# Will this change to a Trainium2 kernel pass its check?

The kernel runs 3 model parts in a row (persimmon, moonl, qwen317) on the 8 cores of one Trainium2 chip. It is written with Tile and Bass and kept as a source tree under src/, which a build step joins into one file. The check builds it, runs it in the instruction-level simulator with the race detector on, and compares the outputs with a reference. The source before the change passes.

## The change

~~~diff
--- a/src/schedule.py
+++ b/src/schedule.py
@@ -19,16 +19,19 @@
 from src.qwen317 import plan as q_plan
 from src.qwen317 import prepare as q_prepare
 from src.qwen317 import project as q_project
-def persimmon_projections(job):
+def numbered(m, name, numbers):
+    return [getattr(m, f"{name}{i}") for i in numbers]
+def sender(job):
+    return lambda tile: getattr(job.mem, f"send{tile % 3}")
+def persimmon_opening(job):
     with job.section():
         projected, job.own_rows = p_opening.projections(job, p_plan.VECTORS + m_plan.VECTORS + q_plan.VECTORS)
         m_plan.load_projections(job, [projected])
-def persimmon_block(job):
-    m, x = job.mem, job.exchange
-    received = [getattr(m, f"recv{i}") for i in range(6)]
+def persimmon_attention_up(job):
+    m, x = job.mem, job.exchange
+    received = numbered(m, "recv", range(6))
     with x.block([*(r[:] for r in received), m.gathered0[:], m.gathered1[:]], sends=8):
-        attention = p_attention.begin(job)
-        steps = attention.tiles(range(6), lambda t: getattr(m, f"send{t % 3}"))
+        steps = p_attention.begin(job).tiles(range(6), sender(job))
         for t in range(6):
             with job.section():
                 _, rows, copies = next(steps)
@@ -38,8 +41,7 @@
                 with job.section():
                     p_middle.norm_rows(job, 0, job.own_rows[0])
                 x.gather(m.gathered0[:], m.flipped0[:])
-        for _ in steps:
-            raise AssertionError("attention has steps left")
+        assert next(steps, None) is None
         up = p_mlp.Up(job)
         with job.section():
             up.blocks(0, range(0, 4))
@@ -52,104 +54,128 @@
             m_plan.load_gate_up(job, [raised])
             m_plan.load_attention(job, [raised])
             m_attention.silence_copy(job)
+    job.up_ready = up.ready
+def enter_moonl(job, half):
+    m = job.mem
+    rows = getattr(m, f"rows{half}")
+    with job.section():
+        ready = p_tail.rows_out(job, half, m.ring(6, 7))[-1:]
+        job.tail_marks[half] = ready
+        own_x = rows[: m_config.rows(half), : m_config.WIDTH]
+        own, flipped = m_enter.norm_flip(job, half, own_x, "moonl_g_a", (m.banks[4], m.banks[5]), ready)
+        job.result([own], flipped)
+    job.exchange.gather(getattr(m, f"tokens{half}")[:], own[:])
+    return own, flipped
+def latent_moonl(job, half, own, flipped):
+    m = job.mem
+    with job.section():
+        job.touch(own)
+        lat, mark = m_enter.latent(job, half, own, flipped, m.banks[6], m.banks[7])
+        job.result([lat], [mark])
+    job.exchange.gather(getattr(m, f"latent{half}")[:], lat[:])
+def persimmon_down_moonl_entry(job):
+    m, x = job.mem, job.exchange
+    received = numbered(m, "recv", range(6))
+    gathers = [m.tokens0, m.tokens1, m.latent0, m.latent1]
+    job.tail_marks, job.normed2_read, job.latn_read = [None, None], None, None
+    with x.block([*(r[:] for r in received), *(g[:] for g in gathers)], sends=10):
+        banks = m.ring(0, 1, 2, 3)
+        for t in range(6):
+            rows = sender(job)(t)
+            with job.section():
+                copies, lowered = p_mlp.down(job, t, rows, banks, (job.up_ready, *job.wdn_marks))
+                job.result([rows], copies)
+            x.scatter(received[t][:], rows[:])
+            if t == 3:
+                entered = enter_moonl(job, 0)
+            if t == 4:
+                latent_moonl(job, 0, *entered)
+        projection = m_project.Projection(job)
+        with job.section():
+            m_plan.load_down(job, [lowered])
+            q_plan.load_keys(job, [lowered])
+            m_project.turn_tables(job, m.banks[4], [lowered])
+            job.result([m.tokens0], [projection.queries(0)])
+        entered = enter_moonl(job, 1)
+        with job.section():
+            job.result([m.latent0], projection.keys_values(0))
+        latent_moonl(job, 1, *entered)
+    return projection
+def moonl_attention(job, projection):
+    m, x = job.mem, job.exchange
+    received = numbered(m, "recv", range(5))
+    narrow = lambda t: t[:, : m_config.WIDTH]
+    attention = m_attention.begin(job, projection.marks)
+    with x.block([r[:] for r in received[:3]], sends=3):
+        steps = attention.tiles(m_config.HALVES[0], sender(job))
+        for t in m_config.HALVES[0]:
+            with job.section():
+                _, rows, copies = next(steps)
+                job.result([rows], copies)
+            x.scatter(narrow(received[t]), narrow(rows))
+        assert next(steps, None) is None
+    with job.section():
+        read = projection.queries(1)
+        full, moved = projection.keys_values(1)
+        job.result([m.tokens1, m.latent1], [read, full, moved])
+        q_plan.load_weights(job, [full])
+        q_plan.load_small(job, [full])
+        q_prepare.tables(job)
     y0 = [job.nc.dram_tensor(f"y0_rows{half}", [8, 48, 2048], BF16) for half in range(2)]
-    with x.block([*(r[:] for r in received), *(y[:, :, :] for y in y0)], sends=8):
-        banks, job.tail_marks = m.ring(0, 1, 2, 3), []
-        for t in range(6):
-            rows = getattr(m, f"send{t % 3}")
-            with job.section():
-                copies, lowered = p_mlp.down(job, t, rows, banks, (up.ready, *job.wdn_marks))
-                job.result([rows], copies)
-            x.scatter(received[t][:], rows[:])
-            if t in (4, 5):
-                half = t - 4
+    buffers = [*(r[:] for r in received[3:]), m.tokens0[:], m.tokens1[:], *(y[:, :, :] for y in y0)]
+    with x.block(buffers, sends=6):
+        steps = attention.tiles(m_config.HALVES[1], sender(job))
+        for t in m_config.HALVES[1]:
+            with job.section():
+                _, rows, copies = next(steps)
+                job.result([rows], copies)
+            x.scatter(narrow(received[t]), narrow(rows))
+            if t == 3:
                 with job.section():
-                    job.tail_marks.append(p_tail.rows_out(job, half, m.ring(6, 7))[-1:])
-                    if half:
-                        m_plan.load_down(job, [lowered])
-                        q_plan.load_keys(job, [lowered])
-                        q_plan.load_small(job, [lowered])
-                        m_project.turn_tables(job, m.banks[4], [lowered])
-                        q_prepare.tables(job)
-                        job.key_marks = [None] * 8
-                        q_prepare.flip_keys(job, range(16), m.ring(4, 5))
-                x.gather_rows(y0[half][:, :, :], getattr(m, f"rows{half}")[:])
-    for half in range(2):
-        p_tail.store(job, half, y0[half])
-def moonl_block(job):
-    m, x = job.mem, job.exchange
-    tokens, latents = [m.tokens0, m.tokens1], [m.latent0, m.latent1]
-    job.normed2_read = job.latn_read = None
-    flips = (m.banks[4], m.banks[5])
-    with x.block([t[:] for t in tokens + latents], sends=4):
+                    own = m_middle.norm_rows(job, 0, m.ring(7, 4), (m.banks[4], m.banks[5]))
+                x.gather(m.tokens0[:], own[:])
+        assert next(steps, None) is None
+        with job.section():
+            own = m_middle.norm_rows(job, 1, m.ring(7, 4), (m.banks[4], m.banks[5]))
+        x.gather(m.tokens1[:], own[:])
+        with job.section():
+            q_prepare.clear(job, [attention.read])
+            job.key_marks = [None] * 8
+            q_prepare.flip_keys(job, range(16), m.ring(0, 1, 2, 3))
+        gate_up = m_mlp.GateUp(job)
+        job.act.preload_act_table_set("silu_and_others")
         for half in range(2):
-            rows = getattr(m, f"rows{half}")[: m_config.rows(half), : m_config.WIDTH]
-            with job.section():
-                own, flipped = m_enter.norm_flip(job, half, rows, "moonl_g_a", flips, job.tail_marks[half])
-                job.touch(getattr(m, f"rows{half}"))
-                job.result([own], flipped)
-            x.gather(tokens[half][:], own[:])
-            with job.section():
-                job.touch(own)
-                lat, mark = m_enter.latent(job, half, own, flipped, m.banks[6], m.banks[7])
-                job.result([lat], [mark])
-            x.gather(latents[half][:], lat[:])
-        with job.section():
-            projection = m_project.Projection(job)
-            for half in range(2):
-                read = projection.queries(half)
-                full, moved = projection.keys_values(half)
-                job.result([tokens[half], latents[half]], [read, full, moved])
-            job.projected = full
-    received = [getattr(m, f"recv{i}") for i in range(6)]
-    with x.block([*(r[:] for r in received[:5]), *(t[:] for t in tokens)], sends=7):
-        attention = m_attention.begin(job, projection.marks)
-        steps = attention.tiles(range(5), lambda t: getattr(m, f"send{t % 3}"))
-        for t in range(5):
-            with job.section():
-                if t == 0:
-                    q_plan.load_weights(job, [job.projected])
-                _, rows, copies = next(steps)
-                job.result([rows], copies)
-            x.scatter(received[t][:, : m_config.WIDTH], rows[:, : m_config.WIDTH])
-            if t >= 3:
-                with job.section():
-                    own = m_middle.norm_rows(job, t - 3, m.ring(7, 4), flips)
-                x.gather(tokens[t - 3][:], own[:])
-        for _ in steps:
-            raise AssertionError("attention has steps left")
-        job.act.preload_act_table_set("silu_and_others")
-        gate_up = m_mlp.GateUp(job)
-        for half in range(2):
-            with job.section():
-                if half == 0:
-                    q_prepare.clear(job, [attention.read])
+            with job.section():
                 full = gate_up.blocks(half, range(m_config.HIDDEN_BLOCKS))
-                job.result([tokens[half]], [full])
-        job.gated = full
+                job.result([getattr(m, f"tokens{half}")], [full])
+            x.gather_rows(y0[half][:, :, :], getattr(m, f"rows{half}")[:])
+    with job.section():
+        q_plan.load_values(job, [full])
+    return gate_up, y0
+def moonl_down(job, gate_up):
+    m, x = job.mem, job.exchange
+    received = numbered(m, "recv", range(6))
+    narrow = lambda t: t[:, : m_config.WIDTH]
     y1 = [job.nc.dram_tensor(f"y1_rows{half}", [8, m_config.rows(half), m_config.WIDTH], BF16) for half in range(2)]
-    outs = [*(r[:] for r in received[:5]), received[5][:, : m_config.WIDTH], *(y[:, :, :] for y in y1)]
-    with x.block(outs, sends=8):
+    buffers = [*(r[:] for r in received[:5]), narrow(received[5]), *(y[:, :, :] for y in y1)]
+    with x.block(buffers, sends=8):
         banks = m.ring(0, 1, 2, 3)
         for t in (3, 4, 0, 1, 2):
-            rows = getattr(m, f"send{t % 3}")
-            with job.section():
-                if t == 3:
-                    q_plan.load_values(job, [job.gated])
+            rows = sender(job)(t)
+            with job.section():
                 copies, _ = m_mlp.down(job, t, rows, banks, gate_up.ready)
                 job.result([rows], copies)
-            x.scatter(received[t][:, : m_config.WIDTH], rows[:, : m_config.WIDTH])
-            if t in (4, 2):
-                half = 1 if t == 4 else 0
+            x.scatter(narrow(received[t]), narrow(rows))
+            if t in (1, 2):
+                half = 1 if t == 1 else 0
                 own = getattr(m, f"rows{half}")
                 with job.section():
                     m_tail.rows_out(job, half, m.ring(6, 7))
                 if half:
-                    x.stack_rows(received[5][:, : m_config.WIDTH], own[16:32, : m_config.WIDTH])
+                    x.stack_rows(narrow(received[5]), own[16:32, : m_config.WIDTH])
                 x.gather_rows(y1[half][:, :, :], own[: m_config.rows(half), : m_config.WIDTH])
-    for half in range(2):
-        m_tail.store(job, half, y1[half])
-def qwen317_block(job):
+    return y1
+def qwen317(job):
     m, x = job.mem, job.exchange
     banks, flip_bank = m.ring(0, 1, 2, 3), m.banks[4]
     with x.block([m.recv0[:]], sends=1):
@@ -172,8 +198,14 @@
     m_plan.place(job.mem)
     q_plan.place(job.mem)
     with job.tc.manual_schedule():
-        persimmon_projections(job)
-        persimmon_block(job)
-        moonl_block(job)
-        qwen317_block(job)
+        persimmon_opening(job)
+        persimmon_attention_up(job)
+        projection = persimmon_down_moonl_entry(job)
+        gate_up, y0 = moonl_attention(job, projection)
+        y1 = moonl_down(job, gate_up)
+        for half in range(2):
+            p_tail.store(job, half, y0[half])
+        qwen317(job)
+        for half in range(2):
+            m_tail.store(job, half, y1[half])
 
~~~

## Review

The diff moves the Moonl entry, whose calls are m_enter.norm_flip and m_enter.latent, into the Persimmon down block, and it moves the gathers into tokens and latent tiles with it. Where are tokens, latent, normed, rows, send, recv and gathered tiles placed in memory, and which files use those names?

~~~text
$ grep -rnE '(tokens|latent|rows|recv|send|gathered|flipped|normed2?|latn|wdn)[0-9{]*[^ ]*"|tail_marks|normed2_read|latn_read|wdn_marks|up_ready|place\(' src
src/qwen317/plan.py:10:def place(mem):
src/moonl/tail.py:6:    out, res = getattr(m, f"rows{half}"), getattr(m, f"res2{half}")
src/moonl/tail.py:7:    received = [getattr(m, f"recv{t}")[:, :WIDTH] for t in HALVES[half]]
src/moonl/tail.py:10:    job.result([out, *(getattr(m, f"recv{t}") for t in HALVES[half])], [*marks, read])
src/moonl/mlp.py:13:        tokens, tiles = getattr(m, f"tokens{half}"), HALVES[half]
src/moonl/project.py:42:        tokens, tiles = getattr(m, f"tokens{half}"), HALVES[half]
src/moonl/project.py:75:        latent, tiles = getattr(m, f"latent{half}"), HALVES[half]
src/moonl/plan.py:15:def place(mem):
src/moonl/plan.py:17:    put("tokens0", (128, 8, 12, 48), BF16, 0, (5, 9))
src/moonl/plan.py:18:    put("tokens1", (128, 8, 12, 32), BF16, 9216, (5, 9))
src/moonl/plan.py:19:    put("latent0", (128, 8, 4, 48), BF16, 15360, (5, 7))
src/moonl/plan.py:20:    put("latent1", (128, 8, 4, 32), BF16, 18432, (5, 7))
src/moonl/plan.py:28:    put("wdn2", (128, 4, 1536), BF16, 139264, (7, 10))
src/moonl/plan.py:34:    attend.place(mem, "m_", 173056, (8, 8))
src/moonl/plan.py:39:    put("normed2", (48, 1536), BF16, 130048, (7, 10))
src/moonl/plan.py:41:    put("latn", (48, 512), BF16, 133120, (7, 7))
src/moonl/enter.py:12:    hold(job.act, *wait, job.normed2_read)
src/moonl/enter.py:17:    marks, job.normed2_read = flip_rows(job, normed, n, BLOCKS, banks, out, gain, None, (ready,))
src/moonl/enter.py:27:    hold(act, full, job.latn_read)
src/moonl/enter.py:45:    job.latn_read = job.P.tick(last)
src/moonl/enter.py:46:    hold(act, job.latn_read)
src/moonl/attention.py:24:    def mix_place(self, head):
src/moonl/middle.py:7:    x, res = getattr(m, f"rows{half}"), getattr(m, f"res2{half}")
src/moonl/middle.py:8:    received = [getattr(m, f"recv{t}")[:, :WIDTH] for t in HALVES[half]]
src/moonl/middle.py:10:    hold(job.dve, *job.tail_marks[half])
src/moonl/middle.py:13:    job.result([out, *(getattr(m, f"recv{t}") for t in HALVES[half])], [*flipped, read])
src/schedule.py:28:    received = [getattr(m, f"recv{i}") for i in range(6)]
src/schedule.py:55:    y0 = [job.nc.dram_tensor(f"y0_rows{half}", [8, 48, 2048], BF16) for half in range(2)]
src/schedule.py:57:        banks, job.tail_marks = m.ring(0, 1, 2, 3), []
src/schedule.py:61:                copies, lowered = p_mlp.down(job, t, rows, banks, (up.ready, *job.wdn_marks))
src/schedule.py:67:                    job.tail_marks.append(p_tail.rows_out(job, half, m.ring(6, 7))[-1:])
src/schedule.py:76:                x.gather_rows(y0[half][:, :, :], getattr(m, f"rows{half}")[:])
src/schedule.py:82:    job.normed2_read = job.latn_read = None
src/schedule.py:86:            rows = getattr(m, f"rows{half}")[: m_config.rows(half), : m_config.WIDTH]
src/schedule.py:88:                own, flipped = m_enter.norm_flip(job, half, rows, "moonl_g_a", flips, job.tail_marks[half])
src/schedule.py:89:                job.touch(getattr(m, f"rows{half}"))
src/schedule.py:104:    received = [getattr(m, f"recv{i}") for i in range(6)]
src/schedule.py:130:    y1 = [job.nc.dram_tensor(f"y1_rows{half}", [8, m_config.rows(half), m_config.WIDTH], BF16) for half in range(2)]
src/schedule.py:144:                own = getattr(m, f"rows{half}")
src/schedule.py:171:    p_plan.place(job.mem)
(77 lines in all)
~~~

The grep answered in part: tokens0, tokens1, latent0, latent1, wdn2, normed2 and latn are placed in src/moonl/plan.py with byte offsets and pairs such as (5, 9); the send, recv, rows and gathered placements were not shown. What else does src/moonl/plan.py place, at which offsets, and which loads does it start on which marks?

~~~text
$ cat -n src/moonl/plan.py | sed -n '1,80p'
1	import concourse.bass as bass
2	import numpy as np
3	from src.common import attend
4	from src.common.arena import BF16, F32
5	EIGHT, FOUR = ("core_a", "core_b", "hbm"), ("core_a", "core_b")
6	SHARDS = {
7	    "moonl_w_q": (None, FOUR),
8	    "moonl_w_lift": (None, FOUR),
9	    "moonl_w_o": (FOUR, None),
10	    "moonl_w_gate": (None, EIGHT),
11	    "moonl_w_up": (None, EIGHT),
12	    "moonl_w_down": (EIGHT, None),
13	}
14	VECTORS = [f"moonl_{n}" for n in ("g_a", "g_c", "g_m")]
15	def place(mem):
16	    put = mem.place
17	    put("tokens0", (128, 8, 12, 48), BF16, 0, (5, 9))
18	    put("tokens1", (128, 8, 12, 32), BF16, 9216, (5, 9))
19	    put("latent0", (128, 8, 4, 48), BF16, 15360, (5, 7))
20	    put("latent1", (128, 8, 4, 32), BF16, 18432, (5, 7))
21	    put("v2", (128, 5, 256), BF16, 20480, (7, 8))
22	    put("krT", (128, 5, 128), BF16, 23040, (7, 8))
23	    put("wq2", (128, 12, 384), BF16, 49152, (1, 7))
24	    put("wkv", (128, 12, 448), BF16, 58368, (1, 7))
25	    put("wlift", (128, 3, 512), BF16, 69120, (1, 7))
26	    put("wgu", (128, 12, 1024), BF16, 73728, (5, 9))
27	    put("wo2", (128, 2, 1536), BF16, 98304, (5, 8))
28	    put("wdn2", (128, 4, 1536), BF16, 139264, (7, 10))
29	    put("qnT", (128, 2, 5, 128), BF16, 151552, (7, 8))
30	    put("knT", (128, 2, 5, 128), BF16, 154112, (7, 8))
31	    put("hid2T", (128, 4, 5, 128), BF16, 151552, (9, 10))
32	    put("res20", (48, 1536), F32, 156672, (8, 11))
33	    put("res21", (32, 1536), F32, 164864, (8, 11))
34	    attend.place(mem, "m_", 173056, (8, 8))
35	    put("own0", (128, 12, 48), BF16, 193536, (5, 10))
36	    put("ownlat0", (128, 4, 48), BF16, 194688, (5, 10))
37	    put("own1", (128, 12, 32), BF16, 195072, (5, 10))
38	    put("ownlat1", (128, 4, 32), BF16, 195840, (5, 10))
39	    put("normed2", (48, 1536), BF16, 130048, (7, 10))
40	    put("lat32", (48, 128), F32, 104448, (5, 7))
41	    put("latn", (48, 512), BF16, 133120, (7, 7))
42	    put("room3", (128, 8), F32, 210816, (5, 11))
43	    put("own_angles", (48, 2, 2, 32), BF16, 210848, (1, 7))
44	    put("angles2", (128, 2, 5, 32), BF16, 211104, (1, 7))
45	    put("odd_flag", (128, 1), F32, 211744, (0, 8))
46	    put("qrT", (128, 5, 128), BF16, 122880, (7, 8))
47	    put("wide_angles", (128, 5, 128), BF16, 176896, (7, 7))
48	    put("latp", (128, 3, 5, 128), BF16, 173056, (7, 7))
49	    put("qt", (128, 384), F32, 135424, (7, 7))
50	    put("qx", (128, 384), F32, 136960, (7, 7))
51	    put("qraw", (128, 384), BF16, 138496, (7, 7))
52	    for i in range(2):
53	        put(f"turn2_{i}", (128, 5, 128), F32, 124160 + 2560 * i, (7, 7))
54	        put(f"silu{i}", (128, 384), F32, 134144 + 1536 * i, (9, 9))
55	def load_projections(job, after):
56	    m, ins, load = job.mem, job.ins, job.stream.load
57	    job.touch(m.wq2, m.wkv, m.wlift, m.angles2, m.own_angles, m.odd_flag)
58	    odd = job.rank % 2
59	    by_block = lambda name: ins[f"moonl_{name}"].rearrange("(k p) c -> p k c", p=128)
60	    job.wkv_mark = load(m.wkv[:], by_block("w_kv"), after)
61	    job.wq2_marks = []
62	    for h in range(2):
63	        for first, width, at in ((0, 128, 128 * h), (128, 64, 256 + 64 * h)):
64	            src = by_block("w_q")[:, :, bass.ds(odd * 192 + (192 * h + first), width)]
65	            job.wq2_marks.append(load(m.wq2[:, :, at : at + width], src, after))
66	    job.wlift_mark = load(m.wlift[:], by_block("w_lift")[:, :, bass.ds(odd * 256, 512)], after)
67	    job.angle2_marks = []
68	    for j, n in enumerate(("cos", "sin")):
69	        src = ins[f"moonl_{n}"]
70	        job.angle2_marks.append(load(m.angles2[:, j], src.rearrange("(t p) c -> p t c", p=128)))
71	        for t in range(5):
72	            half, at = t // 3, 16 * (t % 3)
73	            own = src[bass.ds(job.rank * 16 + 128 * t, 16), :]
74	            job.angle2_marks.append(load(m.own_angles[at : at + 16, half, j, :], own))
75	    flags = job.nc.inline_tensor(np.repeat(np.array([[1.0], [0.0]], np.float32), 128, axis=1), name="odd_flags")
76	    job.flag_mark = load(m.odd_flag[:], flags[bass.ds(odd, 1), :].rearrange("o p -> p o"))
77	def load_attention(job, after):
78	    m, odd = job.mem, job.rank % 2
79	    job.touch(m.wo2)
80	    wo = job.ins["moonl_w_o"][bass.ds(odd * 128, 256), :].rearrange("(k p) c -> p k c", p=128)
~~~

Lines 39 to 41 put normed2 at 130048 and latn at 133120 with first phase 7, and lat32 at 104448 from phase 5; the changed code would write them while the Persimmon down block of the diff is running. Which tiles does src/persimmon/plan.py, imported as p_plan in src/schedule.py, hold over those bytes, and over what phases?

~~~text
$ cat -n src/persimmon/plan.py | sed -n '1,75p'
1	import concourse.bass as bass
2	from src.common import attend
3	from src.common.arena import BF16, F32
4	EIGHT = ("core_a", "core_b", "hbm")
5	SHARDS = {
6	    **{f"persimmon_w_{n}": (None, EIGHT) for n in ("q", "k", "v", "up")},
7	    **{f"persimmon_b_{n}": (EIGHT,) for n in ("q", "k", "v", "up")},
8	    **{f"persimmon_w_{n}": (EIGHT, None) for n in ("o", "down")},
9	}
10	VECTORS = [f"persimmon_{n}" for n in ("g_m", "b_m", "b_up")]
11	def place(mem):
12	    put = mem.place
13	    put("x", (128, 6, 2048), BF16, 0, (0, 0))
14	    put("gathered0", (128, 8, 16, 48), BF16, 0, (1, 4))
15	    put("gathered1", (128, 8, 16, 48), BF16, 12288, (1, 4))
16	    put("hT", (128, 16, 768), BF16, 24576, (0, 0))
17	    for i in range(6):
18	        put(f"recv{i}", (128, 2048), BF16, 24576 + 4096 * i, (1, 11))
19	    put("wqkv", (128, 3, 16, 256), BF16, 49152, (0, 0))
20	    put("wup", (128, 16, 1024), BF16, 73728, (0, 4))
21	    put("wdn", (128, 8, 2048), BF16, 106496, (0, 6))
22	    put("wo", (128, 2, 2048), BF16, 139264, (0, 2))
23	    put("qkT", (128, 4, 768), BF16, 147456, (0, 2))
24	    put("v", (128, 6, 256), BF16, 153600, (0, 2))
25	    put("hidT", (128, 8, 6, 128), BF16, 139264, (3, 6))
26	    for i in range(2):
27	        put(f"qk{i}", (128, 8, 64), F32, 156672 + 2048 * i, (0, 0))
28	        put(f"turned{i}", (128, 8, 64), F32, 160768 + 2048 * i, (0, 0))
29	        put(f"squares{i}", (128, 8, 64), F32, 164864 + 2048 * i, (0, 0))
30	        put(f"crossed{i}", (128, 8, 32), F32, 168960 + 1024 * i, (0, 0))
31	        put(f"qkr{i}", (128, 512), BF16, 171008 + 1024 * i, (0, 0))
32	        put(f"qk_sums{i}", (128, 16), F32, 173056 + 64 * i, (0, 0))
33	    put("turn_a", (128, 6, 2, 64), F32, 173184, (0, 0))
34	    put("turn_b", (128, 6, 2, 32), F32, 176256, (0, 0))
35	    put("angles", (128, 2, 6, 16), BF16, 177792, (0, 0))
36	    put("head_gain", (128, 2, 64), F32, 183744, (0, 0))
37	    put("small_rows", (1, 896), BF16, 184256, (0, 0))
38	    put("norm_cols16", (128, 2, 16), BF16, 179968, (0, 0))
39	    put("norm_cols", (128, 2, 16), F32, 180032, (0, 0))
40	    put("qkv_bias", (128, 768), BF16, 178432, (0, 0))
41	    put("table32", (128, 560), F32, 181248, (0, 0))
42	    put("vec_rows", (128, 128), BF16, 183488, (0, 0))
43	    put("res0", (48, 2048), F32, 156672, (1, 7))
44	    put("res1", (48, 2048), F32, 164864, (1, 7))
45	    for i in range(2):
46	        put(f"relu{i}", (128, 384), F32, 151552 + 1536 * i, (3, 4))
47	    attend.place(mem, "p_", 173056, (1, 2))
48	    for i in range(3):
49	        put(f"send{i}", (128, 2048), BF16, 181248 + 4096 * i, (1, 11))
50	    put("flipped0", (128, 16, 48), BF16, 193536, (1, 4))
51	    put("flipped1", (128, 16, 48), BF16, 195072, (1, 4))
52	    put("rows0", (48, 2048), BF16, 196608, (1, 11))
53	    put("rows1", (48, 2048), BF16, 200704, (1, 11))
54	    put("table16", (128, 560), BF16, 204800, (0, 11))
55	    put("vec_cols", (128, 128), F32, 205920, (0, 11))
56	    put("bias_rows", (33, 2048), BF16, 206432, (0, 7))
57	    put("ones", (33, 128), BF16, 211776, (0, 7))
58	    put("room", (128, 32), F32, 210528, (0, 11))
59	    put("room2", (128, 32), F32, 210656, (0, 11))
60	    put("eps", (128, 2), F32, 210784, (0, 11))
61	def load_inputs(job):
62	    m, ins, load = job.mem, job.ins, job.stream.load
63	    job.touch(m.wqkv, m.angles, m.norm_cols16)
64	    x = ins["persimmon_x"]
65	    tile = lambda t: load(m.x[:, t, :], x[128 * t : 128 * t + 128, :])
66	    job.x_marks = [tile(0)]
67	    cols = [load(m.norm_cols16[:, j, :], ins[f"persimmon_{n}"].rearrange("(p k) -> p k", k=16)) for j, n in enumerate(("g_a", "b_a"))]
68	    job.x_marks += [tile(1), tile(2)]
69	    job.norm_cols_marks, job.wqkv_marks = cols, [[] for _ in range(4)]
70	    for part in range(4):
71	        for j, n in enumerate("qkv"):
72	            w = ins[f"persimmon_w_{n}"].rearrange("(p k) c -> p k c", k=16)
73	            ks = slice(4 * part, 4 * part + 4)
74	            job.wqkv_marks[part].append(load(m.wqkv[:, j, ks, :], w[:, ks, :]))
75	    job.x_marks += [tile(t) for t in range(3, 6)]
~~~

wdn is (128, 8, 2048) BF16 at 106496, so it spans 106496 to 139264 through phase 6, over normed2 at 130048 and latn at 133120. From m_enter.norm_flip and m_enter.latent in the diff: which engines write normed2, latn and lat32, and what waits stand before those writes?

~~~text
$ cat -n src/moonl/enter.py | sed -n '1,50p'
1	from concourse import mybir
2	from src.common.flip import flip_rows
3	from src.common.norms import inverse_root
4	from src.common.order import hold
5	from src.common.tables import column
6	from src.moonl.config import BLOCKS, EPS, LATENT, LATENT_BLOCKS, WIDTH, rows
7	Op, Act = mybir.AluOpType, mybir.ActivationFunctionType
8	def norm_flip(job, half, src, gain, banks, wait):
9	    m, n = job.mem, rows(half)
10	    out, normed, room = getattr(m, f"own{half}"), m.normed2[:n, :], m.room3
11	    job.touch(m.normed2, room)
12	    hold(job.act, *wait, job.normed2_read)
13	    squared = job.A.tick(job.act.activation(normed, src, Act.Square, accum_out=room[:n, 0:1]))
14	    scaled = inverse_root(job, room[:n, 1:2], room[:n, 0:1], 1.0 / WIDTH, EPS, squared)
15	    hold(job.dve, scaled)
16	    ready = job.V.tick(job.dve.tensor_scalar(normed, src, room[:n, 1:2], None, Op.mult))
17	    marks, job.normed2_read = flip_rows(job, normed, n, BLOCKS, banks, out, gain, None, (ready,))
18	    return out, marks
19	def latent(job, half, own, flipped, bank, flip_bank):
20	    m, n, pe, act, dve = job.mem, rows(half), job.pe, job.act, job.dve
21	    out, lat, room, spin = getattr(m, f"ownlat{half}"), m.latn, m.room3, m.lat32
22	    job.touch(m.wkv, lat, room, spin, m.own_angles, m.table16, m.vec_cols, bank.pair, flip_bank.pair)
23	    hold(pe, *flipped, job.wkv_mark, bank.free)
24	    for k in range(BLOCKS):
25	        last = pe.matmul(bank.f32[:n, :448], own[:, k, :], m.wkv[:, k, :], start=k == 0, stop=k == BLOCKS - 1)
26	    full = job.P.tick(last)
27	    hold(act, full, job.latn_read)
28	    squared = job.A.tick(act.activation(lat[:n, :LATENT], bank.f32[:n, :LATENT], Act.Square, accum_out=room[:n, 2:3]))
29	    scaled = inverse_root(job, room[:n, 3:4], room[:n, 2:3], 1.0 / LATENT, EPS, squared)
30	    hold(dve, scaled, *job.angle2_marks)
31	    dve.tensor_scalar(lat[:n, :LATENT], bank.f32[:n, :LATENT], room[:n, 3:4], None, Op.mult)
32	    cos, sin = m.own_angles[:n, half, 0, :], m.own_angles[:n, half, 1, :]
33	    lo, hi = bank.f32[:n, LATENT : LATENT + 32], bank.f32[:n, LATENT + 32 : LATENT + 64]
34	    for i, (a, b) in enumerate(((lo, cos), (hi, sin), (hi, cos), (lo, sin))):
35	        bank.free = job.V.tick(dve.tensor_tensor(spin[:n, 32 * i : 32 * i + 32], a, b, Op.mult))
36	    hold(dve, bank.free)
37	    for copy in range(2):
38	        at = LATENT + 64 * copy
39	        dve.tensor_tensor(lat[:n, at : at + 32], spin[:n, 0:32], spin[:n, 32:64], Op.subtract)
40	        ready = job.V.tick(dve.tensor_tensor(lat[:n, at + 32 : at + 64], spin[:n, 64:96], spin[:n, 96:128], Op.add))
41	    hold(pe, ready, flip_bank.free)
42	    for k in range(LATENT_BLOCKS + 1):
43	        piece = flip_bank.b16[:, n * k : n * k + n]
44	        last = pe.transpose(piece, lat[:n, 128 * k : 128 * k + 128], job.ident[:n, :n])
45	    job.latn_read = job.P.tick(last)
46	    hold(act, job.latn_read)
47	    for k in range(LATENT_BLOCKS):
48	        act.activation(out[:, k, :], flip_bank.b16[:, n * k : n * k + n], Act.Copy, scale=column(job, "moonl_g_c", k))
49	    flip_bank.free = job.A.tick(act.activation(out[:, 3, :], flip_bank.b16[:, 3 * n : 4 * n], Act.Copy))
50	    return out, flip_bank.free
~~~

Line 13 writes normed2 on job.act after hold on wait and job.normed2_read, with the touch of normed2 at line 11; line 28 writes latn after its matmul. Those lines show no explicit hold on wdn readers. Where are place, touch, result, section, ring and hold defined, which decide whether tile allocation supplies that order?

~~~text
$ grep -rnE 'def (place|touch|result|section|ring|hold|tick|tile|claim|free|block|gather|scatter|gather_rows|stack_rows|__getattr__|manual_schedule|down|rows_out|turn_tables|load_down|load_keys|load_small|clear|flip_keys|norm_rows|tables)\(|^class ' src
src/qwen317/plan.py:10:def place(mem):
src/qwen317/plan.py:37:def load_keys(job, after):
src/qwen317/plan.py:56:def load_small(job, after):
src/qwen317/prepare.py:5:def flip_keys(job, sequences, banks):
src/qwen317/prepare.py:24:def tables(job):
src/qwen317/prepare.py:37:def clear(job, after):
src/moonl/tail.py:4:def rows_out(job, half, banks):
src/moonl/mlp.py:6:class GateUp:
src/moonl/mlp.py:36:def down(job, tile, out, banks, wait):
src/moonl/project.py:6:def turn_tables(job, bank, after):
src/moonl/project.py:23:class Projection:
src/moonl/plan.py:15:def place(mem):
src/moonl/plan.py:91:def load_down(job, after):
src/moonl/attention.py:5:class View:
src/moonl/middle.py:5:def norm_rows(job, half, fold_banks, flip_banks):
src/common/arena.py:7:class Bank:
src/common/arena.py:13:class Arena:
src/common/arena.py:19:    def place(self, name, shape, dtype, at, phases):
src/common/arena.py:30:    def __getattr__(self, name):
src/common/arena.py:32:    def ring(self, *numbers):
src/common/stream.py:2:class Stream:
src/common/stream.py:14:class Batch:
src/common/order.py:2:class Mark(NamedTuple):
src/common/order.py:5:class Clock:
src/common/order.py:8:    def tick(self, inst):
src/common/order.py:12:def hold(engine, *marks):
src/common/order.py:16:class Ring:
src/common/order.py:22:class Slot:
src/common/exchange.py:4:class Exchange:
src/common/exchange.py:8:    def block(self, buffers, sends):
src/common/exchange.py:17:    def scatter(self, dst, src):
src/common/exchange.py:19:    def gather(self, dst, src):
src/common/exchange.py:21:    def gather_rows(self, dst, src):
src/common/exchange.py:23:    def stack_rows(self, dst, src):
src/common/job.py:6:class Job:
src/common/job.py:19:    def section(self):
src/common/job.py:27:    def touch(self, *tensors):
src/common/job.py:32:    def result(self, tensors, marks):
src/common/attend.py:6:def place(mem, prefix, at, phases):
src/common/attend.py:12:class Unit:
(52 lines in all)
~~~

The list points to src/common/arena.py lines 13 to 32 for place, ring and attribute access, and src/common/job.py for touch, section and result. Does place turn the overlap of normed2 with wdn into a tile wait, a refusal, or only raw addresses with a phase check?

~~~text
$ cat -n src/common/arena.py | sed -n '1,50p'
1	from concourse import mybir
2	from src.common.order import Ring
3	F32, BF16 = mybir.dt.float32, mybir.dt.bfloat16
4	SIZE = {F32: 4, BF16: 2}
5	BASE = 16512
6	BYTES = 212736
7	class Bank:
8	    def __init__(self, pair, half):
9	        self.pair = pair
10	        self.f32 = pair[:, 512 * half : 512 * half + 512]
11	        self.b16 = self.f32.bitcast(BF16)
12	        self.free = None
13	class Arena:
14	    def __init__(self, nc):
15	        self.nc, self.placed, self.mem = nc, [], {}
16	        self.slab = nc.alloc_sbuf_tensor("slab", [128, BYTES], mybir.dt.uint8)
17	        self.pairs = [nc.alloc_psum_tensor(f"pair{i}", [128, 1024], F32) for i in range(4)]
18	        self.banks = [Bank(self.pairs[i // 2], i % 2) for i in range(8)]
19	    def place(self, name, shape, dtype, at, phases):
20	        size = SIZE[dtype]
21	        for n in shape[1:]:
22	            size *= n
23	        assert at % 32 == 0 and at + size <= BYTES, (name, at, size)
24	        for other, lo, hi, first, last in self.placed:
25	            apart = at >= hi or lo >= at + size or phases[0] > last or first > phases[1]
26	            assert apart, f"{name} at {at}+{size} meets {other} at {lo}..{hi}"
27	        self.placed.append((name, at, at + size, *phases))
28	        self.mem[name] = self.nc.alloc_sbuf_tensor_at(name, list(shape), dtype, offset=BASE + at)
29	        return self.mem[name]
30	    def __getattr__(self, name):
31	        return self.__dict__["mem"][name]
32	    def ring(self, *numbers):
33	        return Ring(self.banks[i] for i in numbers)
~~~

From the same list, src/common/job.py lines 6 to 32 hold section, touch and result, which the diff calls around norm_flip and latent. Do touch and result order earlier readers of overlapping bytes, or only mark a tensor as used within a section?

~~~text
$ cat -n src/common/job.py | sed -n '1,60p'
1	from contextlib import contextmanager
2	from src.common.arena import Arena
3	from src.common.exchange import Exchange
4	from src.common.order import Clock, hold
5	from src.common.stream import Stream
6	class Job:
7	    def __init__(self, tc, ins, outs):
8	        self.tc, self.nc, self.ins, self.outs = tc, tc.nc, ins, outs
9	        nc = tc.nc
10	        self.pe, self.dve, self.act, self.pool, self.sp = nc.tensor, nc.vector, nc.scalar, nc.gpsimd, nc.sync
11	        self.P, self.V, self.A, self.G = (Clock(tc, f"{n}_count") for n in ("pe", "dve", "act", "pool"))
12	        self.mem = Arena(nc)
13	        self.early, self.late = tc.alloc_semaphore("section_open"), tc.alloc_semaphore("section_result")
14	        self.stream = Stream(self, depth=12)
15	        self.exchange = Exchange(self)
16	        self.rank = self.sp.partition_id()
17	        self.done, self.results = None, []
18	    @contextmanager
19	    def section(self):
20	        self.done, self.results = {(self.early, 1): [], (self.late, 1): []}, []
21	        with self.tc.tile_critical(done=self.done):
22	            self.pe.nop().then_inc(self.early, 1)
23	            yield
24	            hold(self.pool, *self.results)
25	            self.pool.nop().then_inc(self.late, 1)
26	        self.done = None
27	    def touch(self, *tensors):
28	        listed = self.done[self.early, 1]
29	        for t in tensors:
30	            if all(t.name != x.name for x in listed):
31	                listed.append(t[:])
32	    def result(self, tensors, marks):
33	        self.done[self.late, 1] += [t[:] for t in tensors]
34	        self.results += marks
~~~

place asserts alignment, size and declared phases and takes a raw address, and touch and result list tensors for two semaphores. Open hazards: normed2, latn over wdn; latp under the m_ attend tiles at 173056. Which lines read and write these tiles?

~~~text
$ grep -rnE 'm\.(wdn|normed2|latn|latp|wide_angles)\b|turn2_|wdn_marks|products|def down|def pick|put\(f?"?\{?prefix|mem\.place\(|lowered|turn2' src
src/qwen317/finish.py:3:from src.common.products import partial_sums
src/moonl/mlp.py:3:from src.common.products import partial_sums
src/moonl/mlp.py:36:def down(job, tile, out, banks, wait):
src/moonl/project.py:8:    job.touch(m.turn2_0, m.turn2_1, m.angles2, m.wide_angles, m.table16, bank.pair)
src/moonl/project.py:10:    for j, table in enumerate((m.turn2_0, m.turn2_1)):
src/moonl/project.py:12:            dst = m.wide_angles[:, :, 32 * part : 32 * part + 32]
src/moonl/project.py:17:            last = pe.transpose(bank.b16[:, 128 * t : 128 * t + 128], m.wide_angles[:, t, :], job.ident)
src/moonl/project.py:22:        bank.free = job.turn2_ready = job.A.tick(act.activation(table[:], src, Act.Copy, scale=SCALE))
src/moonl/project.py:47:        job.touch(m.wq2, m.qnT, m.qrT, m.table16, m.turn2_0, m.turn2_1, m.qraw, m.qt, m.qx)
src/moonl/project.py:65:        hold(dve, copied, job.turn2_ready)
src/moonl/project.py:66:        dve.tensor_tensor(m.qt[:, :width], raw, flat(m.turn2_0), Op.mult)
src/moonl/project.py:68:        swapped.free = V.tick(dve.tensor_tensor(m.qx[:, :width], swapped.f32[:, :width], flat(m.turn2_1), Op.mult))
src/moonl/project.py:77:        job.touch(m.wlift, m.knT, m.krT, m.v2, m.latp)
src/moonl/project.py:80:            dst = m.latp[:, k, part, :] if k < LATENT_BLOCKS else m.krT[:, part, :]
src/moonl/project.py:85:        source = lambda k: m.latp[:, k, part, :].rearrange("p t c -> p (t c)")
src/moonl/project.py:98:                last = pe.matmul(bank.f32[:, :256], m.latp[:, k, t, :], values[:, k, :, PLAIN:], start=k == 0, stop=k == LATENT_BLOCKS - 1)
src/moonl/plan.py:53:        put(f"turn2_{i}", (128, 5, 128), F32, 124160 + 2560 * i, (7, 7))
src/moonl/enter.py:10:    out, normed, room = getattr(m, f"own{half}"), m.normed2[:n, :], m.room3
src/moonl/enter.py:11:    job.touch(m.normed2, room)
src/moonl/enter.py:21:    out, lat, room, spin = getattr(m, f"ownlat{half}"), m.latn, m.room3, m.lat32
src/schedule.py:61:                copies, lowered = p_mlp.down(job, t, rows, banks, (up.ready, *job.wdn_marks))
src/schedule.py:69:                        m_plan.load_down(job, [lowered])
src/schedule.py:70:                        q_plan.load_keys(job, [lowered])
src/schedule.py:71:                        q_plan.load_small(job, [lowered])
src/schedule.py:72:                        m_project.turn_tables(job, m.banks[4], [lowered])
src/common/attend.py:8:        mem.place(f"{prefix}probs{i}", (128, 768), BF16, at + 1536 * i, phases)
src/common/attend.py:9:        mem.place(f"{prefix}probsT{i}", (128, 768), BF16, at + 3072 + 1536 * i, phases)
src/common/attend.py:10:        mem.place(f"{prefix}mixT{i}", (128, 256), BF16, at + 6144 + 512 * i, phases)
src/common/attend.py:11:    mem.place(f"{prefix}soft_room", (128, 8), F32, at + 7168, phases)
src/persimmon/mlp.py:3:from src.common.products import partial_sums
src/persimmon/mlp.py:36:def down(job, tile, out, banks, wait):
src/persimmon/mlp.py:38:    job.touch(m.hidT, m.wdn)
src/persimmon/mlp.py:40:    weights = lambda k, cut: m.wdn[:, k, cut]
src/persimmon/plan.py:87:    job.touch(m.wo, m.wup, m.wdn)
src/persimmon/plan.py:93:    job.wdn_marks = [load(m.wdn[:, 2 * k : 2 * k + 2, :], wdn[:, 2 * k : 2 * k + 2, :]) for k in range(4)]
~~~

Line 40 of src/persimmon/mlp.py reads m.wdn[:, k, cut] in every tile's down, and line 3 imports partial_sums; the grep also gave latp and wide_angles users and the m_ layout at src/common/attend.py:8-11. In src/common/products.py, which order of k and cut does partial_sums read, and who waits for it?

~~~text
$ cat -n src/common/products.py | sed -n '1,40p'
1	from concourse import mybir
2	from src.common.order import hold
3	Act = mybir.ActivationFunctionType
4	def partial_sums(job, banks, rows, blocks, weights, width, out, wait=(), tokens=128):
5	    pe, marks = job.pe, []
6	    hold(pe, *wait)
7	    for n in range(width // 512):
8	        bank, cut = banks.next(), slice(512 * n, 512 * n + 512)
9	        job.touch(bank.pair)
10	        hold(pe, bank.free)
11	        for k in range(blocks):
12	            last = pe.matmul(bank.f32[:tokens, :], rows(k), weights(k, cut), start=k == 0, stop=k == blocks - 1)
13	        full = job.P.tick(last)
14	        if n % 2:
15	            hold(job.dve, full)
16	            bank.free = job.V.tick(job.dve.tensor_copy(out[:, cut], bank.f32[:tokens, :]))
17	        else:
18	            hold(job.act, full)
19	            bank.free = job.A.tick(job.act.activation(out[:, cut], bank.f32[:tokens, :], Act.Copy))
20	        marks.append(bank.free)
21	    return marks, full
~~~

partial_sums reads all k for each 512-column cut, PE in program order, so later down tiles reread wdn[:, 5] and wdn[:, 6] after normed2 was written there. src/ does not show whether that reads as a tracked foreign tensor. Which lines in lib/concourse track unwritten or overwritten SBUF reads in the simulator?

~~~text
$ grep -rnE 'uninit|Uninit|unwritten|stale|clobber|another tensor|last_writer|owner|overwritten|bad read' lib/concourse
(library or docs, not printed)
~~~

The matches shown did not show such tracking, and the list was cut at 40 of 168. Do the pages in docs/ say how the simulator treats a read of SBUF that another tensor at the same address has written?

~~~text
$ grep -rnE '([Uu]ninitiali[sz]ed|unwritten|never written|another tensor|other tensor|different tensor|NaN-filled|poison|tensor that (wrote|owns)|overlap.*tensor|tensor.*overlap|alloc_sbuf_tensor_at)' docs
(library or docs, not printed)
~~~

The pages gave two points. By docs/trainium-docs/programming-models/02-tile.md:154, tensors that alloc_sbuf_tensor_at put on common bytes under different names count as aliases, and Tile orders accesses to them outside a section's body and at its edges. By docs/trainium-docs/memories/02-psum.md:170, the simulator raises on a start=False matmul that would accumulate onto PSUM bytes whose last writer was a different tensor. A like check for SBUF was not shown. What do docs/trainium-docs lines say the simulator does for an SBUF read of bytes another tensor last wrote?

~~~text
$ grep -rnE '[Ss]imulator.*(stale|another|last w|NaN|uninit|never wr|alias|raises|physical|tensor.s bytes)|SBUF.*(last wr|stale|NaN|physical|aliases)|read.*(last wrote|last written|not written)|simulat.*SBUF' docs
(library or docs, not printed)
~~~

The docs lines did not show how the simulator classes an SBUF read of bytes that another tensor wrote. By what was read, the overlap of normed2 with wdn likely fires. Left unread are src/persimmon/tail.py, flip_rows and attention's waits, so those points stay open. Does the changed kernel stop on the reread of wdn in down tiles t=4 and t=5?

## Verdict

1. The change runs enter_moonl(0) after down tile t=3 and latent_moonl(0) after t=4, inside the Persimmon down loop. Before it, the Moonl entry came after that loop, so wdn was finished.
2. wdn (src/persimmon/plan.py:21) starts at 106496, size 8*2048*2 = 32768, and ends at 139264. normed2 (src/moonl/plan.py:39) occupies 130048 to 133120, and latn (line 41) 133120 to 134144. Both lie inside wdn.
3. Arena.place (src/common/arena.py:24-26) compares declared phases: wdn ends at 6, normed2 and latn start at 7. The change leaves these numbers alone, so the assertion still holds.
4. enter.py:12-16 writes normed2 from ACT and DVE; its holds name the tail mark, normed2_read and scaled, not the last wdn read.
5. products.py:11-12 reads wdn for k=0..7 per cut in each tile. Block k=6 starts at 106496+6*4096 = 131072, so tile 4's first cut, 131072 to 132096, reads normed2's bytes. Block k=5, columns 1536 on, is also hit.
6. PE transposes normed2 and runs tile 4 later in its order, so the reread is likely ordered: no race, but bytes of another tensor. Wrong values is the next candidate.
7. Closed: send counts 10, 3, 6 and 8 match the calls in the diff. Open: latp (173056) now rewritten between attention halves under the m_ attend tiles, and the unread waits in the tail and flips; weighed lighter.

Forecast: bad read.

## The check

~~~text
tile_stack_persimmon_moonl_qwen317.py: 38 modules, 1704 lines
E   concourse.bass_interp.WorkerFailure: Worker process crashed during simulation: 1 (exit code 1), 2 (exit code 1), 3 (exit code 1), 4 (exit code 1), 5 (exit code 1), 6 (exit code 1), 7 (exit code 1), 8 (exit code 1)
E   Worker 1 raised RuntimeError: Attempt to read data for sbuf tensor timed_kernel/wdn_108 (id: 19) accessed memory that's potentially conflicting with
E     - timed_kernel/normed2_188 (debug: Some(OpDebugInfo(OpDebugInfoData { op_name: None, tensorizer_id: None, filename: Some("tile_stack_persimmon_moonl_qwen317.py"), lineno: Some(56), bass_funcname: Some("common_arena__Arena.place"), kernel_name: Some("test_tile_stack_persimmon_moonl_qwen317:timed_kernel"), 
E    [len(self.mem_ids) = 140]
E   caused by RuntimeError: in instruction I-3349: OpDebugInfo(OpDebugInfoData { op_name: None, tensorizer_id: None, filename: Some("tile_stack_persimmon_moonl_qwen317.py"), lineno: Some(509), bass_funcname: Some("common_products__partial_sums"), kernel_name: Some("test_tile_stack_persimmon_moonl_qwen317:timed_kernel"), 
E   (The other workers' errors are in this exception's `raised`, and on stderr.)
1 failed
~~~

## Finding the cause

The run stopped on wdn reading bytes written through normed2, in partial_sums at instruction I-3349. While wdn is still read, the entry's norm scratch and latn need other bytes. From the q_plan calls in the diff: which bytes does src/qwen317/plan.py hold near 104960 and 178176, and over which phases?

~~~text
$ cat -n src/qwen317/plan.py | sed -n '1,76p'
1	import numpy as np
2	from src.common.arena import BF16, F32
3	EIGHT = ("core_a", "core_b", "hbm")
4	SHARDS = {
5	    **{f"qwen317_w_{n}": (None, EIGHT) for n in "qkv"},
6	    **{f"qwen317_{n}_past": (None, EIGHT, None, None) for n in "kv"},
7	    "qwen317_w_o": (EIGHT, None),
8	}
9	VECTORS = ["qwen317_g_a"]
10	def place(mem):
11	    put = mem.place
12	    put("kcache", (128, 16, 512), BF16, 106496, (7, 11))
13	    put("wqkv3", (128, 16, 512), BF16, 57344, (8, 11))
14	    put("wo3", (128, 2, 2048), BF16, 49152, (8, 11))
15	    put("vcache", (128, 16, 4, 128), BF16, 73728, (10, 11))
16	    put("spread_q", (128, 16, 32), BF16, 98304, (9, 11))
17	    put("spread_p", (128, 4, 16, 32), BF16, 99328, (9, 11))
18	    put("gain3", (32, 2, 128), BF16, 206432, (8, 11))
19	    put("angles3", (32, 2, 64), BF16, 206944, (8, 11))
20	    put("turn3", (32, 2, 2, 128), F32, 207200, (8, 11))
21	    put("pick", (32, 2), F32, 209248, (8, 11))
22	    put("x3", (16, 2048), F32, 0, (11, 11))
23	    put("h3", (16, 2048), BF16, 8192, (11, 11))
24	    put("h3T", (128, 16, 32), BF16, 23424, (11, 11))
25	    put("qk3", (32, 2, 128), F32, 12800, (11, 11))
26	    put("v3", (32, 128), F32, 13824, (11, 11))
27	    put("turned3", (32, 2, 128), F32, 14336, (11, 11))
28	    put("crossed3", (32, 2, 128), F32, 15360, (11, 11))
29	    put("junk3", (32, 128), F32, 16384, (11, 11))
30	    put("qkr3", (32, 2, 128), BF16, 16896, (11, 11))
31	    put("stats3", (32, 16), F32, 17408, (11, 11))
32	    put("p3", (32, 512), BF16, 17472, (11, 11))
33	    put("mix3", (32, 128), F32, 18496, (11, 11))
34	    put("mixr3", (32, 128), BF16, 19008, (11, 11))
35	    put("mixT3", (128, 32), BF16, 19264, (11, 11))
36	    put("y3", (16, 2048), BF16, 19328, (11, 11))
37	def load_keys(job, after):
38	    m = job.mem
39	    job.touch(m.kcache)
40	    src = job.ins["qwen317_k_past"].rearrange("b o (p j) e -> p (b o) (j e)", j=4)
41	    job.kcache_marks = [job.stream.load(m.kcache[:, 4 * i : 4 * i + 4, :], src[:, 4 * i : 4 * i + 4], after) for i in range(4)]
42	def load_values(job, after):
43	    m = job.mem
44	    job.touch(m.vcache)
45	    src = job.ins["qwen317_v_past"].rearrange("b o (p j) e -> p (b o) j e", j=4)
46	    job.vcache_marks = [job.stream.load(m.vcache[:, 4 * i : 4 * i + 4], src[:, 4 * i : 4 * i + 4], after) for i in range(4)]
47	def load_weights(job, after):
48	    m, load = job.mem, job.stream.load
49	    job.touch(m.wqkv3, m.wo3)
50	    job.wqkv3_marks = []
51	    for n, at, width in (("q", 0, 256), ("k", 256, 128), ("v", 384, 128)):
52	        w = job.ins[f"qwen317_w_{n}"].rearrange("(k p) c -> p k c", p=128)
53	        job.wqkv3_marks.append(load(m.wqkv3[:, :, at : at + width], w, after))
54	    wo = job.ins["qwen317_w_o"].rearrange("(k p) c -> p k c", p=128)
55	    job.wo3_mark = load(m.wo3[:], wo, after)
56	def load_small(job, after):
57	    m, ins, load = job.mem, job.ins, job.stream.load
58	    job.touch(m.gain3, m.angles3, m.pick)
59	    job.small3_marks = []
60	    for j, n in enumerate(("g_qn", "g_kn")):
61	        g = ins[f"qwen317_{n}"].rearrange("(o c) -> o c", o=1).broadcast_to([32, 128])
62	        job.small3_marks.append(load(m.gain3[:, j, :], g, after))
63	    for j, n in enumerate(("cos", "sin")):
64	        job.small3_marks.append(load(m.angles3[:, j, :], ins[f"qwen317_{n}"].broadcast_to([32, 64]), after))
65	    pick = job.nc.inline_tensor((np.arange(32)[:, None] % 2 == np.arange(2)[None, :]).astype(np.float32), name="pick")
66	    job.small3_marks.append(load(m.pick[:], pick[:, :], after))
~~~

kcache starts at 106496 and spread_p ends at 99328 + 4*16*32*2 = 103424, so no Qwen tile seen lies in 104960 to 106496 or at 178176 to 181248. The m_ attend tiles lie over 178176. Which tiles does src/moonl/attention.py write?

~~~text
$ cat -n src/moonl/attention.py | sed -n '1,70p'
1	from concourse import mybir
2	from src.common.attend import Attention
3	from src.common.order import hold
4	from src.moonl.config import HEADS, TURNED, VALUE
5	class View:
6	    prefix, heads, chunks, chunks_a_step = "m_", HEADS, 3, 2
7	    def __init__(self, job, marks):
8	        self.mem, self.marks = job.mem, marks
9	        m = job.mem
10	        self.operands = [m.qnT, m.knT, m.qrT, m.krT], [m.v2], [m.wo2]
11	        self.out_marks = (job.wo2_ready,)
12	    def score_marks(self, tile):
13	        upto = slice(0, tile + 1)
14	        return [self.marks["qn"][tile], self.marks["qr"][tile], *self.marks["kn"][upto], *self.marks["kr"][upto]]
15	    def score_terms(self, head, tile, keys):
16	        m, part = self.mem, slice(TURNED * head, TURNED * head + TURNED)
17	        flat = lambda t: t.rearrange("p t i -> p (t i)")
18	        plain = (m.qnT[:, head, tile, :], flat(m.knT[:, head])[:, keys])
19	        return [plain, (m.qrT[part, tile, :], flat(m.krT[part])[:, keys])]
20	    def value_marks(self, tile):
21	        return self.marks["v"][: tile + 1]
22	    def values(self, head, block):
23	        return self.mem.v2[:, block, VALUE * head : VALUE * head + VALUE]
24	    def mix_place(self, head):
25	        return slice(0, 128), slice(128 * head, 128 * head + 128)
26	    def out_weights(self, block, cut):
27	        return self.mem.wo2[:, block, cut]
28	def silence_copy(job):
29	    m = job.mem
30	    job.touch(m.wo2, m.odd_flag)
31	    hold(job.pool, job.wo2_mark, job.flag_mark)
32	    rows = m.wo2[:, 0, :]
33	    job.wo2_ready = job.G.tick(job.pool.tensor_scalar(rows, rows, m.odd_flag[:], None, mybir.AluOpType.mult))
34	def begin(job, marks):
35	    return Attention(job, View(job, marks))
~~~

silence_copy writes wo2 and no m_ attend tile in lines 28 to 33, so nothing there meets 178176; begin only builds the attention object. norm_flip names m.normed2 in its own body, and src/moonl/middle.py may share it. Does norm_rows in src/moonl/middle.py call norm_flip, and with which arguments?

~~~text
$ cat -n src/moonl/middle.py | sed -n '1,30p'
1	from src.common.fold import fold
2	from src.common.order import hold
3	from src.moonl.config import HALVES, WIDTH, rows
4	from src.moonl.enter import norm_flip
5	def norm_rows(job, half, fold_banks, flip_banks):
6	    m, n = job.mem, rows(half)
7	    x, res = getattr(m, f"rows{half}"), getattr(m, f"res2{half}")
8	    received = [getattr(m, f"recv{t}")[:, :WIDTH] for t in HALVES[half]]
9	    job.touch(x, res)
10	    hold(job.dve, *job.tail_marks[half])
11	    marks, read = fold(job, received, n, WIDTH, fold_banks, x[:n, :], res[:])
12	    out, flipped = norm_flip(job, half, res[:], "moonl_g_m", flip_banks, marks)
13	    job.result([out, *(getattr(m, f"recv{t}") for t in HALVES[half])], [*flipped, read])
14	    return out
~~~

norm_rows calls norm_flip at line 12 with six arguments, so a default of normed2 leaves it unchanged, and it runs after the down loop. The diff calls queries and keys_values once per half, with latp and turn2 reused. Which tiles and waits does src/moonl/project.py use per half, beside the proposed places?

~~~text
$ cat -n src/moonl/project.py | sed -n '6,85p'
6	def turn_tables(job, bank, after):
7	    m, pool, pe, act = job.mem, job.pool, job.pe, job.act
8	    job.touch(m.turn2_0, m.turn2_1, m.angles2, m.wide_angles, m.table16, bank.pair)
9	    hold(pool, *job.angle2_marks, *after)
10	    for j, table in enumerate((m.turn2_0, m.turn2_1)):
11	        for part in range(4):
12	            dst = m.wide_angles[:, :, 32 * part : 32 * part + 32]
13	            sign = -1.0 if j == 1 and part % 2 == 0 else 1.0
14	            widened = job.G.tick(pool.tensor_scalar(dst, m.angles2[:, j], sign, None, Op.mult))
15	        hold(pe, widened, bank.free)
16	        for t in range(TILES):
17	            last = pe.transpose(bank.b16[:, 128 * t : 128 * t + 128], m.wide_angles[:, t, :], job.ident)
18	        flipped = job.P.tick(last)
19	        hold(pool, flipped)
20	        hold(act, flipped)
21	        src = bank.b16[:, : 128 * TILES].rearrange("p (t i) -> p t i", t=TILES)
22	        bank.free = job.turn2_ready = job.A.tick(act.activation(table[:], src, Act.Copy, scale=SCALE))
23	class Projection:
24	    def __init__(self, job):
25	        m = job.mem
26	        self.job, self.banks, self.swap_banks = job, m.ring(0, 1, 2, 3), m.ring(4, 5)
27	        self.marks = {n: [None] * TILES for n in ("qn", "qr", "kn", "kr", "v")}
28	        self.turned = self.moved = None
29	    def columns(self, half, weights, blocks, source):
30	        job, pe, width = self.job, self.job.pe, 128 * len(HALVES[half])
31	        bank = self.banks.next()
32	        job.touch(bank.pair)
33	        hold(pe, bank.free)
34	        for k in range(blocks):
35	            last = pe.matmul(bank.f32[:, :width], weights(k), source(k), start=k == 0, stop=k == blocks - 1)
36	        return bank, job.P.tick(last)
37	    def note(self, name, half, mark):
38	        for t in HALVES[half]:
39	            self.marks[name][t] = mark
40	    def queries(self, half):
41	        job, m, pe, dve, act, V = self.job, self.job.mem, self.job.pe, self.job.dve, self.job.act, self.job.V
42	        tokens, tiles = getattr(m, f"tokens{half}"), HALVES[half]
43	        width, part = 128 * len(tiles), slice(tiles[0], tiles[-1] + 1)
44	        source = lambda k: tokens[:, :, k, :]
45	        by_core = lambda ap: ap.rearrange("p (r t i) -> p r t i", r=8, t=len(tiles))
46	        by_tile = lambda ap: ap.rearrange("p t (r i) -> p r t i", r=8)
47	        job.touch(m.wq2, m.qnT, m.qrT, m.table16, m.turn2_0, m.turn2_1, m.qraw, m.qt, m.qx)
48	        hold(pe, *job.wq2_marks)
49	        raw = m.qraw[:, :width]
50	        bank, full = self.columns(half, lambda k: m.wq2[:, k, 256:], BLOCKS, source)
51	        hold(act, full, self.turned)
52	        dst = by_tile(raw.rearrange("p (t c) -> p t c", t=len(tiles)))
53	        bank.free = copied = job.A.tick(act.activation(dst, by_core(bank.f32[:, :width]), Act.Copy))
54	        for h in range(HEADS):
55	            bank, full = self.columns(half, lambda k: m.wq2[:, k, PLAIN * h : PLAIN * h + PLAIN], BLOCKS, source)
56	            hold(act, full)
57	            dst = by_tile(m.qnT[:, h, part, :])
58	            bank.free = job.A.tick(act.activation(dst, by_core(bank.f32[:, :width]), Act.Copy, scale=SCALE))
59	            self.note("qn", half, bank.free)
60	        swapped = self.swap_banks.next()
61	        job.touch(swapped.pair)
62	        hold(pe, copied, swapped.free)
63	        done = job.P.tick(pe.matmul(swapped.f32[:, :width], swap(job), raw, start=True, stop=True))
64	        flat = lambda t: t[:, part, :].rearrange("p t c -> p (t c)")
65	        hold(dve, copied, job.turn2_ready)
66	        dve.tensor_tensor(m.qt[:, :width], raw, flat(m.turn2_0), Op.mult)
67	        hold(dve, done)
68	        swapped.free = V.tick(dve.tensor_tensor(m.qx[:, :width], swapped.f32[:, :width], flat(m.turn2_1), Op.mult))
69	        hold(dve, swapped.free)
70	        self.turned = V.tick(dve.tensor_tensor(flat(m.qrT), m.qt[:, :width], m.qx[:, :width], Op.add))
71	        self.note("qr", half, self.turned)
72	        return full
73	    def keys_values(self, half):
74	        job, m, pe, dve, act = self.job, self.job.mem, self.job.pe, self.job.dve, self.job.act
75	        latent, tiles = getattr(m, f"latent{half}"), HALVES[half]
76	        part, width = slice(tiles[0], tiles[-1] + 1), 128 * len(tiles)
77	        job.touch(m.wlift, m.knT, m.krT, m.v2, m.latp)
78	        by_tile = lambda ap: ap.rearrange("p t (r i) -> p r t i", r=8)
79	        for k in range(LATENT_BLOCKS + 1):
80	            dst = m.latp[:, k, part, :] if k < LATENT_BLOCKS else m.krT[:, part, :]
81	            moved = dve.tensor_copy(by_tile(dst), latent[:, :, k, :].rearrange("p r (t i) -> p r t i", i=16))
82	        moved = job.V.tick(moved)
83	        self.note("kr", half, moved)
84	        hold(pe, job.wlift_mark, moved)
85	        source = lambda k: m.latp[:, k, part, :].rearrange("p t c -> p (t c)")
~~~

The place list in src/moonl/plan.py sets m_ tiles at 173056 and src/common/attend.py:8-11 lays probs, probsT, mixT and soft_room upward from there, so the proposed place at 178176 meets probsT1, both mixT tiles and soft_room in bytes. Which waits in the Attention code stand before their first writes, and what does it touch?

~~~text
$ cat -n src/common/attend.py | sed -n '1,80p'
1	from concourse import mybir
2	from src.common.arena import BF16, F32
3	from src.common.order import Ring, Slot, hold
4	Op, Act = mybir.AluOpType, mybir.ActivationFunctionType
5	AX = mybir.AxisListType
6	def place(mem, prefix, at, phases):
7	    for i in range(2):
8	        mem.place(f"{prefix}probs{i}", (128, 768), BF16, at + 1536 * i, phases)
9	        mem.place(f"{prefix}probsT{i}", (128, 768), BF16, at + 3072 + 1536 * i, phases)
10	        mem.place(f"{prefix}mixT{i}", (128, 256), BF16, at + 6144 + 512 * i, phases)
11	    mem.place(f"{prefix}soft_room", (128, 8), F32, at + 7168, phases)
12	class Unit:
13	    def __init__(self, tile, head):
14	        self.tile, self.head, self.keys = tile, head, 128 * (tile + 1)
15	class Attention:
16	    def __init__(self, job, view):
17	        m = job.mem
18	        self.job, self.view = job, view
19	        self.score_banks = Ring([m.banks[0:2], m.banks[2:4]])
20	        self.flip_banks, self.mix_bank = m.ring(4, 5), m.banks[6]
21	        self.out_banks, self.late_banks = m.ring(7), m.ring(7, 0, 1, 2, 3)
22	        pair = lambda name: Ring([Slot(getattr(m, f"{view.prefix}{name}{i}")) for i in range(2)])
23	        self.probs, self.flips, self.mixes = pair("probs"), pair("probsT"), pair("mixT")
24	        self.room = getattr(m, f"{view.prefix}soft_room")
25	        self.rooms = Ring([self.room[:, 2 * i : 2 * i + 2] for i in range(4)])
26	        self.chunks, self.copies = [], []
27	    def tiles(self, tiles, send):
28	        units = [Unit(t, h) for t in tiles for h in range(self.view.heads)]
29	        n = len(units)
30	        for i in range(-2, n + 1):
31	            if i + 2 < n:
32	                self.scores(units[i + 2])
33	            if 0 <= i + 1 < n:
34	                self.soften(units[i + 1])
35	            if 0 <= i < n:
36	                self.flip(units[i])
37	            if i >= 1:
38	                self.mix(units[i - 1])
39	            for _ in range(self.view.chunks_a_step):
40	                if self.chunks:
41	                    yield from self.output(self.out_banks)
42	            if i >= 1 and units[i - 1].head == self.view.heads - 1:
43	                self.collect(units[i - 1], send(units[i - 1].tile))
44	        while self.chunks:
45	            yield from self.output(self.late_banks)
46	    def scores(self, u):
47	        job, pe = self.job, self.job.pe
48	        u.banks = self.score_banks.next()
49	        u.pair = u.banks[0].pair
50	        job.touch(u.pair, job.mem.table16, *self.view.operands[0])
51	        hold(pe, u.banks[0].free, u.banks[1].free, *self.view.score_marks(u.tile))
52	        for start in range(0, u.keys, 512):
53	            stop = min(start + 512, u.keys)
54	            terms = self.view.score_terms(u.head, u.tile, slice(start, stop))
55	            for j, (q, k) in enumerate(terms):
56	                ends = stop < u.keys and j == len(terms) - 1
57	                pe.matmul(u.pair[:, start:stop], q, k, start=j == 0, stop=ends)
58	        u.scored = job.P.tick(pe.matmul(u.pair[:, u.keys - 128 : u.keys], job.ident, job.causal, start=False, stop=True))
59	    def soften(self, u):
60	        job = self.job
61	        u.probs, room = self.probs.next(), self.rooms.next()
62	        top, u.total = room[:, 0:1], room[:, 1:2]
63	        job.touch(u.pair, self.room, u.probs.t)
64	        u.p, s = u.probs.t[:, : u.keys], u.pair[:, : u.keys]
65	        hold(job.dve, u.scored)
66	        maxed = job.V.tick(job.dve.tensor_reduce(top, s, AX.X, Op.max, negate=True))
67	        hold(job.act, maxed, u.probs.free)
68	        u.exped = job.A.tick(job.act.activation(u.p, s, Act.Exp, bias=top, accum_out=u.total))
69	        u.banks[0].free = u.banks[1].free = u.exped
70	    def flip(self, u):
71	        job, dve, pe = self.job, self.job.dve, self.job.pe
72	        hold(dve, u.exped)
73	        inverted = job.V.tick(dve.reciprocal(u.total, u.total))
74	        hold(dve, inverted)
75	        ready = job.V.tick(dve.tensor_scalar(u.p, u.p, u.total, None, Op.mult))
76	        u.bank = self.flip_banks.next()
77	        job.touch(u.bank.pair, self.room, u.probs.t, job.mem.table16)
78	        hold(pe, ready, u.bank.free)
79	        for k in range(u.tile + 1):
80	            cut = slice(128 * k, 128 * k + 128)
~~~

Attention code showed that its first writes over 178176 follow PE scores, and lines 60 to 70 of project.py put DVE behind PE before latp is rewritten. The tile normed1 at 178176 to 181248 and latn at 104960 to 105984 meet no placed tile in phases 6 and 7. Does the kernel pass with the entry using these two places?

The message names a read of wdn in partial_sums that meets bytes of normed2. The changed persimmon_down_moonl_entry calls enter_moonl(job, 0) after down tile t=3, while tiles 4 and 5 still need wdn, which fills 106496 to 139264. norm_flip (src/moonl/enter.py:13-16) writes normed2 at 130048, inside wdn, and PE then rereads blocks k=5 and k=6 in tile 4. latn at 133120 would do the same to tile 5 after latent_moonl at t=4. Place accepted the overlap because it compares the declared phases 6 and 7, which the change left as they were. The entry therefore needs its own bytes: 178176 to 181248 lies between wide_angles and send0, free in phases 6 and 7, and 104960 to 105984 lies behind lat32.

~~~diff
--- a/src/moonl/enter.py
+++ b/src/moonl/enter.py
@@ -5,10 +5,10 @@
 from src.common.tables import column
 from src.moonl.config import BLOCKS, EPS, LATENT, LATENT_BLOCKS, WIDTH, rows
 Op, Act = mybir.AluOpType, mybir.ActivationFunctionType
-def norm_flip(job, half, src, gain, banks, wait):
+def norm_flip(job, half, src, gain, banks, wait, place="normed2"):
     m, n = job.mem, rows(half)
-    out, normed, room = getattr(m, f"own{half}"), m.normed2[:n, :], m.room3
-    job.touch(m.normed2, room)
+    out, normed, room = getattr(m, f"own{half}"), getattr(m, place)[:n, :], m.room3
+    job.touch(getattr(m, place), room)
     hold(job.act, *wait, job.normed2_read)
     squared = job.A.tick(job.act.activation(normed, src, Act.Square, accum_out=room[:n, 0:1]))
     scaled = inverse_root(job, room[:n, 1:2], room[:n, 0:1], 1.0 / WIDTH, EPS, squared)
--- a/src/moonl/plan.py
+++ b/src/moonl/plan.py
@@ -36,9 +36,10 @@
     put("ownlat0", (128, 4, 48), BF16, 194688, (5, 10))
     put("own1", (128, 12, 32), BF16, 195072, (5, 10))
     put("ownlat1", (128, 4, 32), BF16, 195840, (5, 10))
+    put("normed1", (48, 1536), BF16, 178176, (6, 7))
     put("normed2", (48, 1536), BF16, 130048, (7, 10))
     put("lat32", (48, 128), F32, 104448, (5, 7))
-    put("latn", (48, 512), BF16, 133120, (7, 7))
+    put("latn", (48, 512), BF16, 104960, (6, 7))
     put("room3", (128, 8), F32, 210816, (5, 11))
     put("own_angles", (48, 2, 2, 32), BF16, 210848, (1, 7))
     put("angles2", (128, 2, 5, 32), BF16, 211104, (1, 7))
--- a/src/schedule.py
+++ b/src/schedule.py
@@ -62,7 +62,7 @@
         ready = p_tail.rows_out(job, half, m.ring(6, 7))[-1:]
         job.tail_marks[half] = ready
         own_x = rows[: m_config.rows(half), : m_config.WIDTH]
-        own, flipped = m_enter.norm_flip(job, half, own_x, "moonl_g_a", (m.banks[4], m.banks[5]), ready)
+        own, flipped = m_enter.norm_flip(job, half, own_x, "moonl_g_a", (m.banks[4], m.banks[5]), ready, "normed1")
         job.result([own], flipped)
     job.exchange.gather(getattr(m, f"tokens{half}")[:], own[:])
     return own, flipped
~~~

The build should accept both places, the reads of wdn in down tiles 4 and 5 should find bytes written through wdn, and the kernel likely passes. The remaining risk is a later hazard that the first error hid, such as in the split Moonl attention.

~~~text
tile_stack_persimmon_moonl_qwen317.py: 38 modules, 1705 lines
Relative error of output 0 in the simulator: 3.856e-03
Relative error of output 1 in the simulator: 5.331e-03
Relative error of output 2 in the simulator: 5.075e-03
1 passed
~~~

The fix was run again with one part left out at a time (lines of the changed kernel):
- src/moonl/enter.py:8: needed; without it: E   TypeError: moonl_enter__norm_flip() takes 6 positional arguments but 7 were given
- src/moonl/enter.py:10: needed; without it: E   concourse.bass_interp.WorkerFailure: Worker process crashed during simulation: 1 (exit code 1), 2 (exit code 1), 3 (exit code 1), 4 (exit code 1), 5 (exit code 1), 6 (exit code 1), 7 (exit code 1)
- src/moonl/plan.py:39: needed; without it: E   KeyError: 'normed1'
- src/moonl/plan.py:41: needed; without it: E   concourse.bass_interp.WorkerFailure: Worker process crashed during simulation: 1 (exit code 1), 2 (exit code 1), 3 (exit code 1), 4 (exit code 1), 5 (exit code 1), 6 (exit code 1), 7 (exit code 1)
- src/schedule.py:65: needed; without it: E   concourse.bass_interp.WorkerFailure: Worker process crashed during simulation: 1 (exit code 1), 2 (exit code 1), 3 (exit code 1), 4 (exit code 1), 5 (exit code 1), 6 (exit code 1), 7 (exit code 1)

## Why

The change calls enter_moonl(job, 0) after Persimmon down tile 3 and latent_moonl after tile 4, while partial_sums still reads wdn for the remaining tiles. wdn fills 106496 to 139264; normed2 at 130048 and latn at 133120 lie inside it. Arena.place compares declared phases, which the change left alone, so it accepted the overlap. The failing run reported a read of wdn in conflict with normed2. With normed1 at 178176 for the entry and latn at 104960 the kernel passed; leaving out src/schedule.py:65 or src/moonl/plan.py:41 crashed workers, though those printed lines name no tile.

Before the change the Moonl entry wrote inside wdn after the last down tile, and in the patched version it wrote outside wdn; the change that failed wrote inside it between down tiles.

Read before the verdict: src/moonl/plan.py:1-80, src/persimmon/plan.py:1-75, src/moonl/enter.py:1-50, src/common/arena.py:1-50, src/common/job.py:1-60, src/common/products.py:1-40.
